# Will this change to a Trainium2 kernel pass its check?

The kernel runs 3 model parts in a row (loftr, citri, dsdec) on the 8 cores of one Trainium2 chip. It is written with Tile and Bass and kept as a source tree under src/, which a build step joins into one file. The check builds it, runs it in the instruction-level simulator with the race detector on, and compares the outputs with a reference. The source before the change passes.

## The change

~~~diff
--- a/src/citri/finish.py
+++ b/src/citri/finish.py
@@ -11,12 +11,13 @@
         wait(v, m)
         marks.append(s.dve(v.tensor_tensor(k["xdT"][:, part, :], k["xdT"][:, part, :], k["x48"][:, :, :], ALU.add)))
     return marks
-def own_scaled(k, s):
-    s.pool(k.nc.gpsimd.tensor_tensor(k["yls"][:, :], k["yb"][:, :], k["ls"][:, :], ALU.mult))
-def own_rows(k, s):
-    g = k.nc.gpsimd
-    wait(g, s.pool(g.tensor_tensor(k["yls"][:, :], k["yls"][:, :], k["sig"][:, :], ALU.mult)))
+def own(k, s, gate):
+    v = k.nc.vector
+    m = s.dve(v.tensor_tensor(k["yls"][:, :], k["yb"][:, :], k["ls"][:, :], ALU.mult))
+    wait(v, m, gate)
+    m = s.dve(v.tensor_tensor(k["yls"][:, :], k["yls"][:, :], k["sig"][:, :], ALU.mult))
+    wait(v, m)
     x = k["y0p"][:, :].unsqueeze(1).to_broadcast([128, 2, 512])
-    s.pool(g.tensor_tensor(k["y1"][:, :].rearrange("p (h c) -> p h c", h=2), k["yls"][:, :].rearrange("p (h c) -> p h c", h=2),
-                           x, ALU.add))
+    return s.dve(v.tensor_tensor(k["y1"][:, :].rearrange("p (h c) -> p h c", h=2),
+                                 k["yls"][:, :].rearrange("p (h c) -> p h c", h=2), x, ALU.add))
 
--- a/src/citri/mlp.py
+++ b/src/citri/mlp.py
@@ -23,10 +23,17 @@
         m = s.dve(nc.vector.tensor_reduce(k["hsum32"][:, part], k["hidc"][:, part, :], AX.X, ALU.add))
     wait(nc.vector, m)
     return marks, s.dve(nc.vector.tensor_copy(k["hsum"][:, :], k["hsum32"][:, :]))
-def down(k, s, hidden):
+def sums(k, s, ready):
+    nc, ps = k.nc, k.bank16(TURN)[0:HIDDEN, 0:128]
+    wait(nc.tensor, ready)
+    wait(nc.vector, s.pe(nc.tensor.transpose(ps, k["hsum"][:, :], k["ident"][:, :])))
+    return s.dve(nc.vector.tensor_copy(k["msg_hsum"][:, :], ps))
+def down(k, s, hidden, meanwhile):
     nc, done = k.nc, []
     for piece, (bank, lo, n) in enumerate(DOWN):
         out, cols = k.bank(bank)[:, 0:n], slice(lo, lo + n)
+        if piece == 1:
+            meanwhile()
         if piece < 2:
             add_bias(k, out, "citri_b_down0", lo // 512, cols=slice(lo % 512, lo % 512 + n))
         for i in range(HIDDEN):
--- a/src/citri/plan.py
+++ b/src/citri/plan.py
@@ -18,7 +18,9 @@
         Slot("hidc", (128, HIDDEN, 128), BF16, w, 4096, "up", "down"),
         Slot("hsum", (128, HIDDEN), BF16, c, 2752, "up", "up"),
         Slot("hsum32", (128, HIDDEN), F32, c, 4192, "up", "up"),
-        Slot("land_hsum", (128, 8, HIDDEN), BF16, c, 6432, "load", "pool"),
+        Slot("msg_hsum", (HIDDEN, 128), BF16, w, 24768, "up", "up"),
+        Slot("land_hsum", (128, 128), BF16, c, 6432, "load", "pool"),
+        Slot("parts", (128, 8, HIDDEN), BF16, w, 25024, "pool", "pool"),
         Slot("mean", (128, CHUNKS), F32, c, 2784, "pool", "pool"),
         Slot("yb", (128, 1024), BF16, w, 8192, "down", "citri_out"),
         Slot("y1", (128, 1024), BF16, w, 10240, "citri_out", "y1_out"),
@@ -27,7 +29,7 @@
         Slot("y0p", (128, 512), BF16, w, 12576, "conv", "citri_out"),
         Slot("ls", (128, 1024), BF16, w, 16896, "down", "citri_out"),
         Slot("sig", (128, 1024), BF16, w, 18944, "own_gate", "citri_out"),
-        Slot("yls", (128, 1024), BF16, w, 20992, "kept", "citri_out"),
+        Slot("yls", (128, 1024), BF16, w, 20992, "own_gate", "citri_out"),
         Slot("y48s", (128, CHUNKS, KEPT), BF16, w, 23552, "down", "down"),
         Slot("x48s", (128, HALF, KEPT), BF16, w, 24320, "handover", "conv"),
         Slot("x48", (128, HALF, KEPT), BF16, w, 29696, "load", "kept"),
--- a/src/citri/pool.py
+++ b/src/citri/pool.py
@@ -5,11 +5,14 @@
 MEAN, SQUEEZE, EXCITE, ROWS = 0, 1, 3, (0, 3)
 def run(k, s):
     nc, v = k.nc, k.nc.vector
+    ps = k.bank16(SQUEEZE)[:, 0:128]
+    wait(v, s.pe(nc.tensor.transpose(ps, k["land_hsum"][:, :], k["ident"][:, :])))
+    wait(nc.tensor, s.dve(v.tensor_copy(k["parts"][:, :, :].rearrange("p r i -> p (r i)"), ps)))
     parts = k.bank(MEAN)[:, 0:8 * CHUNKS].rearrange("p (c r) -> p c r", r=8)
     for c in range(CHUNKS):
         for i in range(HIDDEN):
             m = nc.tensor.matmul(parts[:, c, :], k[f"w_down{i // 4}"][:, i % 4, 128 * c:128 * c + 128],
-                                 k["land_hsum"][:, :, i], start=i == 0, stop=i == HIDDEN - 1, skip_group_check=True)
+                                 k["parts"][:, :, i], start=i == 0, stop=i == HIDDEN - 1, skip_group_check=True)
     last = s.pe(m)
     wait(v, last)
     m = s.dve(v.tensor_reduce(k["mean"][:, :], parts, AX.X, ALU.add))
@@ -37,5 +40,6 @@
         cols = slice(512 * half, 512 * half + 512)
         add_bias(k, k.bank(bank), "citri_b_ex0", half)
         wait(nc.scalar, s.pe(nc.tensor.matmul(k.bank(bank), k["squeezed"][:, :], k["w_ex"][:, cols], start=False, stop=True)))
-        s.act(nc.scalar.activation(k["sig"][:, cols], k.bank(bank), ACT.Sigmoid))
+        m = s.act(nc.scalar.activation(k["sig"][:, cols], k.bank(bank), ACT.Sigmoid))
+    return m
 
--- a/src/citri/run.py
+++ b/src/citri/run.py
@@ -1,19 +1,12 @@
-from src.citri import finish, mlp
+from src.citri import mlp
 from src.common import warm
 from src.common.names import ACT
 from src.common.sync import Section
 def hidden(k):
-    with Section(k, "citri_mlp", pe="hTc hidc yb ident pick bias2 w_up0 w_up1 w_up2 w_up3 w_down0 w_down1 w_down2 w_down3 "
+    with Section(k, "citri_mlp", pe="hTc hidc hsum yb ident pick bias2 w_up0 w_up1 w_up2 w_up3 w_down0 w_down1 w_down2 w_down3 "
                                     "b2 b3 b4 b5 b6 b7",
-                 act="hidc vecs2 primed half b2 b3 b4 b5", dve="hidc hsum32 yb y48s b2 b5 b6 b7") as s:
+                 act="hidc vecs2 primed half b2 b3 b4 b5", dve="hidc hsum32 hsum yb y48s b2 b5 b6 b7") as s:
         marks, sums = mlp.up(k, s)
         warm.prime(k, s, ACT.Sigmoid)
-        s.early(sums, "hsum")
-        mlp.kept(k, s, mlp.down(k, s, marks))
-def own_scaled(k):
-    with Section(k, "citri_own_scaled", pool="yb ls yls") as s:
-        finish.own_scaled(k, s)
-def own_rows(k):
-    with Section(k, "citri_own_rows", pool="yls sig y0p y1") as s:
-        finish.own_rows(k, s)
+        mlp.kept(k, s, mlp.down(k, s, marks, lambda: s.early(mlp.sums(k, s, sums), "msg_hsum")))
 
--- a/src/common/exchange.py
+++ b/src/common/exchange.py
@@ -11,8 +11,8 @@
     links.wait_inc(links.sems[-1], k.nc.gpsimd.remote_dma_broadcast_local_sem_inc, acquire_for_writing=[mine],
                    block_collective=last)
     links.wait_inc(links.sems[sem], inc, acquire=[out])
-def gather(k, sem, out, mine, last=False):
-    _broadcast(k, sem, out, mine, last, repeat="R p f -> S p R f")
+def gather(k, sem, out, mine, pattern="R p f -> S p R f", last=False):
+    _broadcast(k, sem, out, mine, last, repeat=pattern)
 def scatter(k, sem, out, mine, pattern="R p S f -> S p R f", last=False):
     _broadcast(k, sem, out, mine, last, rearrange=pattern)
 def arms(k):
--- a/src/dsdec/run.py
+++ b/src/dsdec/run.py
@@ -3,6 +3,7 @@
 from src.common.names import ACT
 from src.common.sync import Section
 from src.dsdec import absorb, cache, context, ffn, fresh, merge, project, scores
+PIECES = range(12, 15)
 LATS = " ".join(f"lat{b}" for b in range(6))
 def turn_cache(k, name, numbers, engines=("act", "dve")):
     with Section(k, name, **cache.touched(numbers, engines)) as s:
@@ -15,31 +16,29 @@
         absorb.fill(k, s, *names)
 def query(k):
     with Section(k, "dsdec_query",
-                 pe="land_hsum w_sq mean16 squeezed w_ex sqT ones ident hT1 w_qd0 w_qd1 w_kv qn ukT qnT qr lat3 lat4 "
+                 pe="ones land_hsum parts w_sq mean16 squeezed w_ex sqT ident hT1 w_qd0 w_qd1 w_kv qn ukT qnT qr lat5 "
                     "b0 b1 b2 b3 b4 b5 b6 b7",
                  act="vecs2 squeezed gate xdT sqT qnT msg_q latT b1 b2 b5 b6",
-                 dve="mean vecs2 mean16 gate gls y48 x48 xdT hT1 small qn kvs turns qc qs qr msg_q b0 b1 b3 b4 b7",
+                 dve="parts mean vecs2 mean16 gate gls y48 x48 xdT hT1 small qn kvs turns qc qs qr msg_q b0 b1 b3 b4 b7",
                  pool="small half") as s:
         last, gate = pool.run(k, s)
         s.early(last, "w_down0 w_down1 w_down2 w_down3")
-        m = ()
-        for i in (7, 8, 9):
-            m = cache.piece(k, s, i, "act", m, bank=2)
-            warm.spin(k, 2, bank=5)
-        warm.spin(k, 4, bank=5)
+        cache.piece(k, s, 11, "act", bank=2)
+        warm.spin(k, 3, bank=5)
         absorb.run(k, s, *project.run(k, s, finish.kept(k, s, gate)))
 def wait_for_queries(k):
-    lists = cache.touched(range(10, 15))
+    lists = cache.touched(PIECES)
     with Section(k, "dsdec_wait", pe=lists["pe"] + " pick bias2 squeezed w_ex xsel b0 b1 b3",
-                 act=lists["act"] + " primed half b0 b3", dve=lists["dve"] + " xdT xsel xs b1") as s:
-        pool.rows(k, s)
-        s.early(("act", s.count["act"]), "sig")
+                 act=lists["act"] + " primed half b0 b3", dve=lists["dve"] + " xdT xsel xs yb ls yls sig y0p b1") as s:
+        gate = pool.rows(k, s)
+        s.early(gate, "sig")
         warm.prime(k, s, ACT.Exp)
         merge.residual(k, s)
-        cache.pieces(k, s, range(10, 15))
+        s.early(finish.own(k, s, gate), "y1")
+        cache.pieces(k, s, PIECES)
 def score(k):
     with Section(k, "dsdec_score", pe="ones q32 qd latT rotT new newT rotn rotnT ident b0 b1 b2 b3",
-                 act="land_q land_k junk q32 p small b2", pool="land_q qd small half",
+                 act="land_q land_k junk q32 qd p small b2", pool="small half",
                  dve="land_q land_k q32 small turns kc ks rotn g_c new newT rotnT dots owner spread b1 b2 b3") as s:
         ready, dense = scores.operands(k, s)
         new = fresh.normed(k, s)
--- a/src/dsdec/scores.py
+++ b/src/dsdec/scores.py
@@ -11,7 +11,7 @@
     q32 = k["q32"][:, :, :, :].rearrange("p c (i t) x -> p t c i x", t=2)
     even = s.dve(nc.vector.tensor_copy(q32[:, 0, :, :, 0:16], halves[:, 0]))
     odd = s.act(nc.scalar.copy(q32[:, 1, :, :, 16:32], halves[:, 1]))
-    dense = s.pool(nc.gpsimd.tensor_copy(k["qd"][:, :, :].rearrange("p c (j x) -> p c j x", x=16), land.rearrange("p x c j -> p c j x")))
+    dense = s.act(nc.scalar.copy(k["qd"][:, :, :].rearrange("p c (j x) -> p c j x", x=16), land.rearrange("p x c j -> p c j x")))
     return (even, odd), dense
 def past(k, s, t, ready):
     nc, out = k.nc, k.bank(PAST)[0:ROWS, :]
--- a/src/loftr/run.py
+++ b/src/loftr/run.py
@@ -25,7 +25,7 @@
         query.run(k, s)
 def middle(k):
     with Section(k, "loftr_middle",
-                 pe="land_state ident sx qT mixa mixb mixT xa xb pick bias x2na x2nb h2T hidT xT_lo xT_hi un lat2 lat3 ones vec_rows2 "
+                 pe="land_state ident sx qT mixa mixb mixT xa xb pick bias x2na x2nb h2T hidT xT_lo xT_hi un lat4 lat5 ones vec_rows2 "
                     "b0 b1 b2 b3 b4 b5 b6 b7",
                  act="primed half sx mixT x2a x2b vecs h2T hidT xT_hi edges cstat un hTc vecs2 latT b0 b1 b2 b3 b4 b5 b6 b7",
                  dve="sx inv mixa mixb mixT stats statsb stat_a stat_b x2na x2nb vecs h2T x2a x2b ident taps diag_a xT_lo edges "
@@ -37,8 +37,8 @@
         def piece(*numbers, bank=None):
             for i in numbers:
                 pieces.append(cache.piece(k, s, i, "act", pieces[-1] if pieces else (), bank))
-        mixed = mix.run(k, s, state_in, lambda *read: (attn_out.start(k, *state_in, *read), piece(4), warm.spin(k, 2, bank=6)))
-        h2, x2 = attn_out.run(k, s, mixed, lambda: (warm.spin(k, 3, bank=6), piece(5), warm.spin(k, 3, bank=6)))
+        mixed = mix.run(k, s, state_in, lambda *read: (attn_out.start(k, *state_in, *read), piece(8), warm.spin(k, 2, bank=6)))
+        h2, x2 = attn_out.run(k, s, mixed, lambda: (warm.spin(k, 3, bank=6), piece(9), warm.spin(k, 3, bank=6)))
         hidden = mlp.up(k, s, h2)
         taps.by_dve(k, s, 0)
         diag = taps.by_dve(k, s, 1)
@@ -58,7 +58,7 @@
         last = conv.convolve(k, s, 3)
         s.early(last, "diag_b")
         warm.spin(k, 3, bank=4)
-        piece(6, bank=5)
+        piece(10, bank=5)
         warm.spin(k, 3, bank=4)
         conv.turned(k, s, *conv.normed(k, s, first, last))
         for mark in (turned, y["b", 1]):
--- a/src/schedule.py
+++ b/src/schedule.py
@@ -28,7 +28,7 @@
     k.stream.group("vectors_early", nc.scalar, vectors.rows(k, "vec_rows", vectors.EARLY))
     k.stream.group("taps", nc.scalar, vectors.taps(k))
     k.stream.group("bias_early", nc.scalar, vectors.bias_rows(k, range(4)))
-    k.stream.run("stream_loftr", loftr_load.weights(k, "w_v", "w_q", "w_o") + dsdec_load.cache(k)[0:3])
+    k.stream.run("stream_loftr", loftr_load.weights(k, "w_v", "w_q", "w_o") + dsdec_load.cache(k)[0:5])
     k.stream.group("vectors_late", nc.sync, vectors.rows(k, "vec_rows2", vectors.LATE) + vectors.bias_rows(k, range(4, 8)))
     k.stream.group("tables", nc.sync, consts.rest(k, table) + dsdec_load.constants(k))
     loftr_load.fills(k)
@@ -54,10 +54,10 @@
     k.stream.pause("land_state")
     up, down = loftr_load.weights(k, "w_mup", "w_mdown")
     lat = dsdec_load.cache(k)
-    k.stream.run("stream_loftr2", [up, lat[3], down, *lat[4:]])
+    k.stream.run("stream_loftr2", [up, down, *lat[5:]])
     k.stream.run("stream_citri", citri_load.weights(k))
     loftr.queries(k)
-    dsdec.turn_cache(k, "cache_a", range(0, 4))
+    dsdec.turn_cache(k, "cache_a", range(0, 8))
     loftr.middle(k)
     rows_from_first(k, 2, k["x48"][:, :, :].rearrange("p c t -> p (c t)"), k["x48s"][:, :, :].rearrange("p c t -> p (c t)"))
     rows_to_first(k, 4, [(lambda r: k.rows0[r], k["y0a"][:, :]), (lambda r: k.tail0[r], k["y0b"][0:32, :])], [k.rows0, k.tail0])
@@ -65,26 +65,23 @@
         k.nc.scalar.dma_start(out=k["y0p"][64 * odd:64 * odd + 64, :], in_=k["y0a"][odd::2, :])
     k.stream.run("stream_query", citri_load.scale(k) + dsdec_load.early(k))
     citri.hidden(k)
-    gather(k, 1, k["land_hsum"][:, :, :], k["hsum"][:, :])
+    gather(k, 1, k["land_hsum"][:, :], k["msg_hsum"][:, :], "R p f -> S (R p) f")
     dsdec.fill(k, "hT1", "sqT", "msg_q", "q32", "p32")
     rows_from_first(k, 3, k["y48"][:, :, :].rearrange("p c t -> p (c t)"), k["y48s"][:, :, :].rearrange("p c t -> p (c t)"), last=True)
     k.stream.pause("y48")
-    k.stream.run("stream_middle", dsdec_load.middle(k))
+    k.stream.run("stream_middle", dsdec_load.middle(k) + dsdec_load.late(k))
 def last_layer(k):
-    citri.own_scaled(k)
     dsdec.turn_uk(k)
     dsdec.query(k)
     dsdec.fill(k, "xs", "mixTd", "hidTd")
     scatter(k, 0, k["land_q"][:, :, :], k["msg_q"][:, :, :])
     scatter(k, 1, k["land_k"][:, :, :], k["kvs"][:, :], "R (S j) f -> S j R f")
     dsdec.wait_for_queries(k)
-    citri.own_rows(k)
     rows_to_first(k, 7, [(lambda r: k.rows1[r, 0::2, :], k["y1"][0:64, :]), (lambda r: k.rows1[r, 1::2, :], k["y1"][64:128, :])], [k.rows1])
     k.stream.pause("land_q")
-    k.stream.run("stream_late", dsdec_load.late(k))
+    k.stream.run("stream_last", dsdec_load.last(k))
     store(k, k.outs[0][0:1024, :], k.rows0.rearrange("r p f -> (r p) f"))
     store(k, k.outs[0][1024:1280, :], k.tail0.rearrange("r p f -> (r p) f"))
-    k.stream.run("stream_last", dsdec_load.last(k))
     dsdec.score(k)
     dsdec.attend(k)
     scatter(k, 2, k["land_c"][:, :, :], k["msg_c"][:, :, :])
~~~

## Review

The change moves the hidden sums through a transpose, moves finish.own to the vector engine, and reorders streams and cache pieces. How do Section, early and wait in sync.py order the tiles declared in the pe, act, dve and pool lists?

~~~text
$ cat -n src/common/sync.py | sed -n '1,36p'
1	ENGINES = ("pe", "act", "dve", "pool")
2	def lines(tc):
3	    return {e: tc.alloc_semaphore(f"line_{e}") for e in ENGINES}
4	class Section:
5	    def __init__(self, k, name, **uses):
6	        self.k, self.uses, self.done = k, uses, {}
7	        self.count = dict.fromkeys(ENGINES, 0)
8	        self.guard = k.tc.tile_critical(name=name, done=self.done)
9	    def __enter__(self):
10	        self.guard.__enter__()
11	        return self
12	    def __exit__(self, *error):
13	        if error[0] is None:
14	            for e, names in self.uses.items():
15	                assert self.count[e], f"{e} has no mark"
16	                self.early((self.k.lines[e], self.count[e]), names)
17	            assert all(e in self.uses for e in ENGINES if self.count[e]), "an engine's tensors are not listed"
18	        return self.guard.__exit__(*error)
19	    def early(self, mark, names):
20	        mark = (self.k.lines.get(mark[0], mark[0]), mark[1]) if isinstance(mark[0], str) else mark
21	        self.done.setdefault(mark, []).extend(self.k[n][:] for n in names.split())
22	    def _mark(self, engine, inst):
23	        self.count[engine] += 1
24	        inst.then_inc(self.k.lines[engine], 1)
25	        return self.k.lines[engine], self.count[engine]
26	    def pe(self, inst):
27	        return self._mark("pe", inst)
28	    def act(self, inst):
29	        return self._mark("act", inst)
30	    def dve(self, inst):
31	        return self._mark("dve", inst)
32	    def pool(self, inst):
33	        return self._mark("pool", inst)
34	def wait(engine, *marks):
35	    for sem, count in marks:
36	        engine.wait_ge(sem, count)
~~~

Sync.py answered: lines 14 to 17 require at least one mark on every listed engine, and line 16 hands each listed tile over at the last count of each engine that lists it; early can add other marks. Which docs pages and lines state the rules of tile_critical, its done marks and its tile lists?

~~~text
$ grep -rnE 'done=|tile_critical' docs
(library or docs, not printed)
~~~

The grep pointed to docs/trainium-docs/programming-models/02-tile.md lines 118 to 160 for critical sections. What do those lines require of done marks?

~~~text
$ cat -n docs/trainium-docs/programming-models/02-tile.md | sed -n '116,166p'
(library or docs, not printed)
~~~

The docs page answered for sections with done=: a tile listed under several values counts as finished once all of them are reached, and an increment of a listed semaphore is held until the count of the section before it is full. Which lat slots does cache.piece use for pieces 8 to 14?

~~~text
$ cat -n src/dsdec/cache.py | sed -n '1,47p'
1	from src.common import warm
2	from src.common.sync import wait
3	from src.dsdec.config import LATC, OWN_HEADS, PASTC, ROT, SEQS
4	BANK, SPIN = {"dve": 6, "act": 7}, 4
5	PIECES = [(b, c) for b in range(SEQS) for c in range(0, LATC, 2)] + [(b, LATC) for b in range(0, SEQS, 2)]
6	def piece(k, s, i, engine, last=(), bank=None):
7	    nc, (b, c) = k.nc, PIECES[i]
8	    rows = ROT if c == LATC else 128
9	    ps = k.bank16(bank or BANK[engine])[0:rows, :].rearrange("p (x s e) -> p x s e", x=2, s=PASTC)
10	    wait(nc.tensor, *last)
11	    for x in range(2):
12	        for n in range(PASTC):
13	            source = k["rot"][:, b + x, n, :] if c == LATC else k[f"lat{b}"][:, n, 128 * (c + x):128 * (c + x) + 128]
14	            m = nc.tensor.transpose(ps[:, x, n, :], source, k["ident"][:, :])
15	    m = s.pe(m)
16	    out = k["rotT"][:, b:b + 2, :] if c == LATC else k["latT"][:, b, c:c + 2, :]
17	    ps = ps.rearrange("p x s e -> p x (s e)")
18	    if engine == "act":
19	        wait(nc.scalar, m)
20	        return (s.act(nc.scalar.copy(out, ps)),)
21	    wait(nc.vector, m)
22	    return (s.dve(nc.vector.tensor_copy(out, ps)),)
23	def pieces(k, s, numbers, engines=("act", "dve")):
24	    last = dict.fromkeys(engines, ())
25	    for n, i in enumerate(numbers):
26	        engine = engines[n % len(engines)]
27	        last[engine] = piece(k, s, i, engine, last[engine])
28	        warm.spin(k, 2, bank=SPIN)
29	    return last
30	def touched(numbers, engines=("act", "dve")):
31	    out = {"pe": {"ident", "ones", f"b{SPIN}"}}
32	    for n, i in enumerate(numbers):
33	        (b, c), engine = PIECES[i], engines[n % len(engines)]
34	        out["pe"] |= {"rot" if c == LATC else f"lat{b}", f"b{BANK[engine]}"}
35	        out.setdefault(engine, set()).update({"rotT" if c == LATC else "latT", f"b{BANK[engine]}"})
36	    return {engine: " ".join(sorted(names)) for engine, names in out.items()}
37	def keys_up(k, s):
38	    nc, marks = k.nc, []
39	    for h in range(OWN_HEADS):
40	        ps = k.bank16(BANK["act"] - h)[:, 0:512]
41	        for c in range(LATC):
42	            m = nc.tensor.transpose(ps[:, 128 * c:128 * c + 128], k["w_uk"][:, c, h, :], k["ident"][:, :])
43	        marks.append(s.pe(m))
44	    wait(nc.scalar, marks[1])
45	    s.act(nc.scalar.copy(k["ukT"][:, 0, :], k.bank16(BANK["act"])[:, 0:512]))
46	    wait(nc.vector, marks[1])
47	    s.dve(nc.vector.tensor_copy(k["ukT"][:, 1, :], k.bank16(BANK["act"] - 1)[:, 0:512]))
~~~

Cache.py answered: pieces 0 to 11 run per sequence, two per lat slot, and 12 to 14 use rot, one per pair of sequences, so 8 and 9 read lat4, and 10 and 11 read lat5 as relisted. Which bank is TURN in citri/mlp.py, which banks do up, DOWN and kept use, and what orders them?

~~~text
$ cat -n src/citri/mlp.py | sed -n '1,50p'
1	from src.citri.config import CHUNKS, HIDDEN, KEPT
2	from src.common.names import ACT, ALU, AX
3	from src.common.sync import wait
4	from src.common.vectors import add_bias, of
5	UP = (2, 3, 4, 5)
6	DOWN, TURN = ((6, 0, 512), (7, 512, 256), (2, 768, 256)), 5
7	def up(k, s):
8	    nc, marks = k.nc, []
9	    for group, bank in enumerate(UP):
10	        out = k.bank(bank)
11	        for q in range(4):
12	            for c in range(CHUNKS):
13	                m = nc.tensor.matmul(out[:, 128 * q:128 * q + 128], k[f"w_up{group}"][:, c, 128 * q:128 * q + 128],
14	                                     k["hTc"][:, c, :].rearrange("p (i t) -> p t i", t=2), start=c == 0, stop=c == CHUNKS - 1, skip_group_check=True)
15	        wait(nc.scalar, s.pe(m))
16	        for q in range(4):
17	            i = 4 * group + q
18	            m = s.act(nc.scalar.activation(k["hidc"][:, i, :], out[:, 128 * q:128 * q + 128], ACT.Gelu_apprx_tanh,
19	                                           bias=of(k, "citri_b_up0", i)))
20	        marks.append(m)
21	        part = slice(4 * group, 4 * group + 4)
22	        wait(nc.vector, m)
23	        m = s.dve(nc.vector.tensor_reduce(k["hsum32"][:, part], k["hidc"][:, part, :], AX.X, ALU.add))
24	    wait(nc.vector, m)
25	    return marks, s.dve(nc.vector.tensor_copy(k["hsum"][:, :], k["hsum32"][:, :]))
26	def down(k, s, hidden):
27	    nc, done = k.nc, []
28	    for piece, (bank, lo, n) in enumerate(DOWN):
29	        out, cols = k.bank(bank)[:, 0:n], slice(lo, lo + n)
30	        if piece < 2:
31	            add_bias(k, out, "citri_b_down0", lo // 512, cols=slice(lo % 512, lo % 512 + n))
32	        for i in range(HIDDEN):
33	            if piece == 0 and i % 4 == 0:
34	                wait(nc.tensor, hidden[i // 4])
35	            if piece == 2 and i == 0:
36	                add_bias(k, out, "citri_b_down0", 1, cols=slice(lo % 512, lo % 512 + n))
37	            m = nc.tensor.matmul(out, k["hidc"][:, i, :], k[f"w_down{i // 4}"][:, i % 4, cols], start=False,
38	                                 stop=i == HIDDEN - 1)
39	        wait(nc.vector, s.pe(m))
40	        done.append(s.dve(nc.vector.tensor_copy(k["yb"][:, cols], out)))
41	    return done
42	def kept(k, s, done):
43	    nc, rows = k.nc, slice(64, 64 + KEPT)
44	    ps = k.bank16(TURN)[:, 0:CHUNKS * KEPT].rearrange("p (c t) -> p c t", c=CHUNKS)
45	    for c in range(CHUNKS):
46	        if c in (0, 4, 6):
47	            wait(nc.tensor, done[(c - 2) // 2 if c else 0])
48	        m = nc.tensor.transpose(ps[:, c, :], k["yb"][rows, 128 * c:128 * c + 128], k["ident"][rows, rows])
49	    wait(nc.vector, s.pe(m))
50	    return s.dve(nc.vector.tensor_copy(k["y48s"][:, :, :], ps))
~~~

Citri/mlp.py line 6 makes TURN bank 5. Hazard: kept at lines 46 to 48 waits done[0] before writing bank 5, and sums puts its bank 5 read after done[0], so nothing seen orders them. Does add_bias in vectors.py add a PE wait?

~~~text
$ cat -n src/common/vectors.py | sed -n '24,53p'
24	def of(k, name, i=0, count=1):
25	    at = i
26	    for n, rows in ROWS.items():
27	        if n == name:
28	            break
29	        at += rows
30	    tile, at = ("vecs", at) if name in EARLY else ("vecs2", at - FIRST)
31	    return k[tile][:, at:at + count]
32	def add_bias(k, out, name, i=0, rows=128, cols=slice(0, 512)):
33	    r = BIAS.index((name, 512 * i))
34	    return k.nc.tensor.matmul(out, k["pick"][:, r % 4, 0:rows], k[table(r)][:, cols], start=True, stop=False)
35	def table(r):
36	    return "bias" if r < 4 else "bias2"
37	def rows(k, slot, names):
38	    out, at = [], 0
39	    for name in names:
40	        source = k.ins["citri_b_sq0" if name == "spare" else name][:].rearrange("(r c) -> r c", c=128)
41	        out.append((slot, k[slot][at:at + ROWS[name], :], source))
42	        at += ROWS[name]
43	    return out
44	def bias_rows(k, which):
45	    return [(table(r), k[table(r)][r % 4:r % 4 + 1, :], k.ins[BIAS[r][0]][BIAS[r][1]:BIAS[r][1] + 512].rearrange("(r c) -> r c", r=1))
46	            for r in which]
47	def taps(k):
48	    return [("tap_rows", k["tap_rows"][0:TAPS, :], k.ins["citri_taps0"][:, :].rearrange("j (c e) -> (j c) e", e=128))]
49	def turn(k, s, rows, source, out, bank, *ready):
50	    nc, turned = k.nc, k.bank16(bank)
51	    wait(nc.tensor, *ready)
52	    wait(nc.vector, s.pe(nc.tensor.transpose(turned[:, 0:rows], k[source][0:rows, :], k["ident"][0:rows, 0:rows])))
53	    return s.dve(nc.vector.tensor_copy(k[out][:, :], turned[:, 0:rows]))
~~~

Lines 32 to 34 answered: add_bias is a bare matmul without a wait, so the bank 5 hazard stays open and likely fires. Which docs lines say how the race detector judges two engines touching PSUM?

~~~text
$ grep -rnE '[Rr]ace detector|race detection|detect_race' docs
(library or docs, not printed)
~~~

The grep pointed to docs memories/02-psum.md lines 189 and 206; line 206 says that the simulator's race detector flags unordered accesses of one bank and quadrant by two engines, also where their bytes differ. Which exceptions do the lines around them give?

~~~text
$ cat -n docs/trainium-docs/memories/02-psum.md | sed -n '180,216p'
(library or docs, not printed)
~~~

Docs lines 183 to 206 answered: unordered accesses of one bank and quadrant by PE and DVE are flagged, and no exception covers bank 5 in partitions 0 to 15. Which banks and waits does citri/pool.py use after the new transpose, and what marks sig?

~~~text
$ cat -n src/citri/pool.py | sed -n '1,40p'
1	from src.citri.config import CHUNKS, HIDDEN
2	from src.common.names import ACT, ALU, AX
3	from src.common.sync import wait
4	from src.common.vectors import add_bias, of
5	MEAN, SQUEEZE, EXCITE, ROWS = 0, 1, 3, (0, 3)
6	def run(k, s):
7	    nc, v = k.nc, k.nc.vector
8	    parts = k.bank(MEAN)[:, 0:8 * CHUNKS].rearrange("p (c r) -> p c r", r=8)
9	    for c in range(CHUNKS):
10	        for i in range(HIDDEN):
11	            m = nc.tensor.matmul(parts[:, c, :], k[f"w_down{i // 4}"][:, i % 4, 128 * c:128 * c + 128],
12	                                 k["land_hsum"][:, :, i], start=i == 0, stop=i == HIDDEN - 1, skip_group_check=True)
13	    last = s.pe(m)
14	    wait(v, last)
15	    m = s.dve(v.tensor_reduce(k["mean"][:, :], parts, AX.X, ALU.add))
16	    wait(v, m)
17	    m = s.dve(v.scalar_tensor_tensor(k["mean16"][:, :], k["mean"][:, :], 1.0 / 1024, of(k, "citri_b_down0", 0, CHUNKS),
18	                                     ALU.mult, ALU.add))
19	    sq, ex = k.bank(SQUEEZE)[:, 0:1], k.bank(EXCITE)[:, 0:CHUNKS]
20	    wait(nc.tensor, m)
21	    for c in range(CHUNKS):
22	        m = nc.tensor.matmul(sq, k["w_sq"][:, c, :], k["mean16"][:, c:c + 1], start=c == 0, stop=c == CHUNKS - 1)
23	    wait(nc.scalar, s.pe(m))
24	    m = s.act(nc.scalar.activation(k["squeezed"][:, :], sq.to_broadcast([128, 128]), ACT.Relu, bias=of(k, "citri_b_sq0")))
25	    wait(nc.tensor, m)
26	    for c in range(CHUNKS):
27	        m = nc.tensor.matmul(ex[:, c:c + 1], k["w_ex"][:, 128 * c:128 * c + 128], k["squeezed"][:, 0:1], start=True, stop=True)
28	    wait(v, s.pe(m))
29	    m = s.dve(v.tensor_tensor(k["gate"][:, :], ex, of(k, "citri_b_ex0", 0, CHUNKS), ALU.add))
30	    wait(nc.scalar, m)
31	    m = s.act(nc.scalar.activation(k["gate"][:, :], k["gate"][:, :], ACT.Sigmoid))
32	    wait(v, m)
33	    return last, s.dve(v.tensor_tensor(k["gls"][:, :], k["gate"][:, :], of(k, "citri_ls0", 0, CHUNKS), ALU.mult))
34	def rows(k, s):
35	    nc = k.nc
36	    for half, bank in enumerate(ROWS):
37	        cols = slice(512 * half, 512 * half + 512)
38	        add_bias(k, k.bank(bank), "citri_b_ex0", half)
39	        wait(nc.scalar, s.pe(nc.tensor.matmul(k.bank(bank), k["squeezed"][:, :], k["w_ex"][:, cols], start=False, stop=True)))
40	        s.act(nc.scalar.activation(k["sig"][:, cols], k.bank(bank), ACT.Sigmoid))
~~~

Pool.py answered: the new transpose writes bank 1, and PE waits for the mark of the DVE copy out of it before SQUEEZE writes that bank again, and gate is the last ACT mark after both sig halves. Who waits for the dense copy in dsdec/scores.py, now that it is an ACT mark, and can the ACT order there block?

~~~text
$ cat -n src/dsdec/scores.py | sed -n '1,51p'
1	from src.common.names import ACT, ALU, AX
2	from src.common.sync import wait
3	from src.dsdec.config import LATC, OWN_HEADS, PARTS, ROT, ROWS, SCALE, SEQS
4	PAST, NEW = 2, 3
5	def part(k, name, c):
6	    return k[name][0:ROT, c] if c == LATC else k[name][:, c]
7	def operands(k, s):
8	    nc = k.nc
9	    land = k["land_q"][:, :, :].rearrange("p r (h c j) -> p (r h) c j", h=OWN_HEADS, c=PARTS)
10	    halves = land.rearrange("p x c (i t) -> p t c i x", t=2)
11	    q32 = k["q32"][:, :, :, :].rearrange("p c (i t) x -> p t c i x", t=2)
12	    even = s.dve(nc.vector.tensor_copy(q32[:, 0, :, :, 0:16], halves[:, 0]))
13	    odd = s.act(nc.scalar.copy(q32[:, 1, :, :, 16:32], halves[:, 1]))
14	    dense = s.pool(nc.gpsimd.tensor_copy(k["qd"][:, :, :].rearrange("p c (j x) -> p c j x", x=16), land.rearrange("p x c j -> p c j x")))
15	    return (even, odd), dense
16	def past(k, s, t, ready):
17	    nc, out = k.nc, k.bank(PAST)[0:ROWS, :]
18	    wait(nc.tensor, ready)
19	    for c in range(PARTS):
20	        for g in range(SEQS // 2):
21	            j = 2 * g + t
22	            cache = k["rotT"][:, j, :] if c == LATC else k["latT"][:, j, c, :]
23	            m = nc.tensor.matmul(out[32 * g:32 * g + 32, :], part(k, "q32", c)[:, j, :], cache, start=t + c == 0,
24	                                 stop=t == 1 and c == PARTS - 1, skip_group_check=True)
25	    return s.pe(m)
26	def new(k, s, *ready):
27	    nc, new = k.nc, k.bank(NEW)[0:ROWS, 0:SEQS]
28	    wait(nc.tensor, *ready)
29	    for c in range(PARTS):
30	        m = nc.tensor.matmul(new, part(k, "qd", c), k["rotnT"][:, :] if c == LATC else k["newT"][:, c, :], start=c == 0,
31	                             stop=c == PARTS - 1)
32	    return s.pe(m)
33	def softmax(k, s, past, new):
34	    v, a, small = k.nc.vector, k.nc.scalar, k["small"]
35	    out = k.bank(PAST)[0:ROWS, :]
36	    wait(v, past)
37	    top = s.dve(v.tensor_reduce(small[0:ROWS, 10:11], out, AX.X, ALU.max))
38	    wait(v, new)
39	    m = s.dve(v.tensor_tensor(k["dots"][:, :], k.bank(NEW)[0:ROWS, 0:SEQS], k["owner"][:, :], ALU.mult))
40	    wait(v, m)
41	    m = s.dve(v.tensor_reduce(small[0:ROWS, 9:10], k["dots"][:, :], AX.X, ALU.add))
42	    wait(v, top, m)
43	    m = s.dve(v.tensor_scalar(small[0:ROWS, 11:12], small[0:ROWS, 10:11], small[0:ROWS, 9:10], -SCALE, ALU.max, ALU.mult))
44	    wait(a, m)
45	    s.act(a.activation(k["p"][:, :], out, ACT.Exp, bias=small[0:ROWS, 11:12], scale=SCALE, accum_out=small[0:ROWS, 12:13]))
46	    m = s.act(a.activation(small[0:ROWS, 13:14], small[0:ROWS, 9:10], ACT.Exp, bias=small[0:ROWS, 11:12], scale=SCALE))
47	    wait(v, m)
48	    s.dve(v.tensor_scalar(k["spread"][:, :], k["owner"][:, :], small[0:ROWS, 13:14], None, ALU.mult))
49	    m = s.dve(v.tensor_tensor(small[0:ROWS, 14:15], small[0:ROWS, 12:13], small[0:ROWS, 13:14], ALU.add))
50	    wait(v, m)
51	    s.dve(v.reciprocal(small[0:ROWS, 15:16], small[0:ROWS, 14:15]))
~~~

Scores.py answered: new waits the dense mark at line 28 on PE, and the ACT copy stands behind odd with no wait of its own in the body. The bank 5 hazard is settled as unordered. Does the check report a race there?

## Verdict

1. The change adds sums between the first two pieces of down: PE transposes hsum into TURN, bank 5 (mlp.py line 6), and DVE copies it to msg_hsum.
2. Before, kept also used bank 5 (line 44). The last ACT mark of up, which down waits for on PE (line 34), covered the earlier use of that bank in up.
3. Now DVE runs the yb copy of piece 0 (done[0]), then the bank 5 copy, then the copy of piece 1 (done[1]). At c = 0 kept waits done[0], which precedes the bank 5 copy; the wait for done[1] comes at c = 4. Transposes 0 to 3 therefore write bank 5 with no wait on its reader. Matmuls of pieces 1 and 2 add no DVE wait, and add_bias (vectors.py line 34) is a bare matmul. Tile adds no waits between the instructions of a body (02-tile.md line 118), and 02-psum.md line 206 flags unordered accesses by bank and quadrant. This should fire.
4. Closed: pool.run reuses bank 1 behind a DVE mark that PE waits; gate follows both sig halves; new waits dense (scores.py line 28); pieces 8 to 11 match the relisted lat slots by cache.py line 5, and 12 to 14 read rot.
5. Open: acceptance of the pattern S (R p) f was not shown; merge.residual and the loftr plan were not read. These weigh less than step 3.

Forecast: data race.

## The check

~~~text
tile_stack_loftr_citri_dsdec.py: 47 modules, 1686 lines
E   concourse.bass_interp.WorkerRaceCondition: Worker process crashed during simulation: 1 (exit code 1), 2 (exit code 1), 3 (exit code 1), 4 (exit code 1), 5 (exit code 1), 6 (exit code 1), 7 (exit code 1), 8 (exit code 1)
E   Worker 1 raised bass_rust.PsumBankConflict: PSUM bank conflict (core 0): PE WRITE(bank5) and the earlier DVE READ(bank5) both use PSUM bank 5, partitions 0-31, and nothing orders them: the earlier instruction is DVE instruction #123 and engine PE is only synchronized with DVE instructions through #122. Two engines may not access one 2048-byte PSUM bank within the same 32-partition quadrant at the same time, reads included and whether or not their bytes overlap (here partitions 0-15 on DVE and 0-127 on PE): the bank is one single-ported RAM per partition and the hardware does not arbitrate. On trn2 the NEFF runs to completion and NRT reports TRAINIUM_NC_ERROR_TYPE_PSUM_COLLISION (NRT_EXEC_COMPLETED_WITH_ERR, code 1004), a colliding read can return corrupted data and a colliding Activation or DVE write is mostly dropped; measured for every pairing of a PE write, an Activation read or write and a DVE read or write in one block, clean across quadrants and across banks. Order the two with a semaphore wait, or put them on different banks. (neuron-cc's scheduler fences such pairs, in a 
E   Prior Instruction I-3498 : DVE TensorCopy wait:S[line_pe]>=59 out=[dt.bfloat16@timed_kernel/msg_hsum_172_set:[[128, 16], [1, 128]]] in=[dt.bfloat16@bank5_set:[[1024, 16], [1, 128]]]  update:S[line_dve]++1 layer=timed_kernel
E   Current Instruction I-3538 :  PE Matmult wait:S[line_dve]>=78 out=[dt.bfloat16@bank5_set:[[1024, 128], [1, 48]]] in=[dt.bfloat16@timed_kernel/ident_94_set+8256:[[128, 48], [1, 48]], dt.bfloat16@timed_kernel/yb_176_set+65536:[[1024, 48], [1, 128]]] start_tensor_calc=True stop_tensor_calc=True is_transpose=True tile_size=(64, 128) tile_position=(64, 0)  layer=timed_kernel
E   Prior READ AP: PhysicalAccessPattern(ap=[[1024, 16], [1, 128]], offset=0, dtype=dt.bfloat16, dynamic_ap_info=None, memref='bank5', memsetref='bank5_set', shape_register=None, bass_ap=None)
E   Current WRITE AP: PhysicalAccessPattern(ap=[[1024, 128], [1, 48]], offset=0, dtype=dt.bfloat16, dynamic_ap_info=None, memref='bank5', memsetref='bank5_set', shape_register=None, bass_ap=None)
E   Prior Instruction Traceback:
E     File "test_sim_stack_loftr_citri_dsdec.py", line 1161, in test_tile_stack_loftr_citri_dsdec
E       _rtest()
E     File "test_sim_stack_loftr_citri_dsdec.py", line 867, in test_tile_stack_loftr_citri_dsdec
E       _ret = tile_stack_loftr_citri_dsdec_kernel(tc, ins, outs)
E     File "src/main.py:18, in tile_stack_loftr_citri_dsdec_kernel
E       schedule__run(common_kernel__Kernel(tc, ins, outs, schedule__slots(), schedule__ORDER))
E     File "src/schedule.py:44, in schedule__run
E       schedule__first_layers(k)
E     File "src/schedule.py:67, in schedule__first_layers
E       citri_run__hidden(k)
E     File "src/citri/run.py:11, in citri_run__hidden
E       citri_mlp__kept(k, s, citri_mlp__down(k, s, marks, lambda: s.early(citri_mlp__sums(k, s, sums), "msg_hsum")))
E     File "src/citri/mlp.py:36, in citri_mlp__down
E       meanwhile()
E     File "src/citri/run.py:11, in <lambda>
E       citri_mlp__kept(k, s, citri_mlp__down(k, s, marks, lambda: s.early(citri_mlp__sums(k, s, sums), "msg_hsum")))
E     File "src/citri/mlp.py:30, in citri_mlp__sums
E       return s.dve(nc.vector.tensor_copy(k["msg_hsum"][:, :], ps))
E   Current Instruction Traceback:
E     File "test_sim_stack_loftr_citri_dsdec.py", line 1161, in test_tile_stack_loftr_citri_dsdec
E       _rtest()
E     File "test_sim_stack_loftr_citri_dsdec.py", line 867, in test_tile_stack_loftr_citri_dsdec
E       _ret = tile_stack_loftr_citri_dsdec_kernel(tc, ins, outs)
E     File "src/main.py:18, in tile_stack_loftr_citri_dsdec_kernel
E       schedule__run(common_kernel__Kernel(tc, ins, outs, schedule__slots(), schedule__ORDER))
E     File "src/schedule.py:44, in schedule__run
E       schedule__first_layers(k)
E     File "src/schedule.py:67, in schedule__first_layers
E       citri_run__hidden(k)
E     File "src/citri/run.py:11, in citri_run__hidden
E       citri_mlp__kept(k, s, citri_mlp__down(k, s, marks, lambda: s.early(citri_mlp__sums(k, s, sums), "msg_hsum")))
E     File "src/citri/mlp.py:55, in citri_mlp__kept
E       m = nc.tensor.transpose(ps[:, c, :], k["yb"][rows, 128 * c:128 * c + 128], k["ident"][rows, rows])
E   (The other workers' errors are in this exception's `raised`, and on stderr.)
1 failed
~~~

## Finding the cause

The run answered: the detector names the DVE copy to msg_hsum, instruction 123, against a PE transpose of kept into bank 5, synchronized only through 122. How do sums, down and kept stand in the changed mlp.py?

~~~text
$ cat -n src/citri/mlp.py | sed -n '24,57p'
24	    wait(nc.vector, m)
25	    return marks, s.dve(nc.vector.tensor_copy(k["hsum"][:, :], k["hsum32"][:, :]))
26	def sums(k, s, ready):
27	    nc, ps = k.nc, k.bank16(TURN)[0:HIDDEN, 0:128]
28	    wait(nc.tensor, ready)
29	    wait(nc.vector, s.pe(nc.tensor.transpose(ps, k["hsum"][:, :], k["ident"][:, :])))
30	    return s.dve(nc.vector.tensor_copy(k["msg_hsum"][:, :], ps))
31	def down(k, s, hidden, meanwhile):
32	    nc, done = k.nc, []
33	    for piece, (bank, lo, n) in enumerate(DOWN):
34	        out, cols = k.bank(bank)[:, 0:n], slice(lo, lo + n)
35	        if piece == 1:
36	            meanwhile()
37	        if piece < 2:
38	            add_bias(k, out, "citri_b_down0", lo // 512, cols=slice(lo % 512, lo % 512 + n))
39	        for i in range(HIDDEN):
40	            if piece == 0 and i % 4 == 0:
41	                wait(nc.tensor, hidden[i // 4])
42	            if piece == 2 and i == 0:
43	                add_bias(k, out, "citri_b_down0", 1, cols=slice(lo % 512, lo % 512 + n))
44	            m = nc.tensor.matmul(out, k["hidc"][:, i, :], k[f"w_down{i // 4}"][:, i % 4, cols], start=False,
45	                                 stop=i == HIDDEN - 1)
46	        wait(nc.vector, s.pe(m))
47	        done.append(s.dve(nc.vector.tensor_copy(k["yb"][:, cols], out)))
48	    return done
49	def kept(k, s, done):
50	    nc, rows = k.nc, slice(64, 64 + KEPT)
51	    ps = k.bank16(TURN)[:, 0:CHUNKS * KEPT].rearrange("p (c t) -> p c t", c=CHUNKS)
52	    for c in range(CHUNKS):
53	        if c in (0, 4, 6):
54	            wait(nc.tensor, done[(c - 2) // 2 if c else 0])
55	        m = nc.tensor.transpose(ps[:, c, :], k["yb"][rows, 128 * c:128 * c + 128], k["ident"][rows, rows])
56	    wait(nc.vector, s.pe(m))
57	    return s.dve(nc.vector.tensor_copy(k["y48s"][:, :, :], ps))
~~~

The lines answered: sums reads bank 5 at line 30 behind done[0], while kept at line 54 waits done[0] for its first four transposes and done[1] just from chunk 4. Does waiting done[1] before chunk 0 remove the conflict, and does the rest of the change then pass?

The message names a PE write and an earlier DVE read of bank 5: the copy to msg_hsum (mlp.py line 30, DVE instruction 123) and the first transpose of kept (line 55). TURN is bank 5 for both. In DVE order done[0], the yb copy of piece 0, comes first, then the copy of line 30 that meanwhile() at line 36 adds, then done[1]. The wait of line 54 at chunk 0 is for done[0], printed as line_dve at 78, and leaves PE synchronized with DVE instructions through 122, one short of 123. The matmuls of pieces 1 and 2 carry no DVE wait. The line of the change that set it off is the call of meanwhile() ahead of piece 1. A wait for done[1] at chunk 0 covers the copy, as done[1] follows it on DVE.

~~~diff
--- a/src/citri/mlp.py
+++ b/src/citri/mlp.py
@@ -50,8 +50,8 @@
     nc, rows = k.nc, slice(64, 64 + KEPT)
     ps = k.bank16(TURN)[:, 0:CHUNKS * KEPT].rearrange("p (c t) -> p c t", c=CHUNKS)
     for c in range(CHUNKS):
-        if c in (0, 4, 6):
-            wait(nc.tensor, done[(c - 2) // 2 if c else 0])
+        if c in (0, 6):
+            wait(nc.tensor, done[2 if c else 1])
         m = nc.tensor.transpose(ps[:, c, :], k["yb"][rows, 128 * c:128 * c + 128], k["ident"][rows, rows])
     wait(nc.vector, s.pe(m))
     return s.dve(nc.vector.tensor_copy(k["y48s"][:, :, :], ps))
~~~

The bank 5 conflict should be gone, since PE waits for the mark of done[1], which DVE reaches after its read of bank 5. The check likely passes; the residual risk is in parts that this run did not reach, such as the later sections of the change.

~~~text
tile_stack_loftr_citri_dsdec.py: 47 modules, 1686 lines
Relative error of output 0 in the simulator: 2.714e-03
Relative error of output 1 in the simulator: 3.326e-03
Relative error of output 2 in the simulator: 4.614e-03
1 passed
~~~

## Why

The change adds sums to src/citri/mlp.py, which uses TURN, PSUM bank 5, as kept also does. On DVE the order becomes the yb copy of piece 0 (done[0]), the copy from bank 5 into msg_hsum, then the yb copy of piece 1 (done[1]). The first transpose of kept wrote bank 5 after a wait for done[0] on line_dve. The run reported PsumBankConflict: the DVE read was instruction 123, and PE was synchronized with DVE through 122. The patch put the wait for done[1] ahead of that transpose; the check then passed, which bears the mechanism out. To carry away: the wait ahead of kept's first bank 5 write held where its mark came after the last earlier read of that bank, and failed where a DVE read came after the mark.

Read before the verdict: src/common/sync.py:1-36, docs/trainium-docs/programming-models/02-tile.md:116-166, src/dsdec/cache.py:1-47, src/citri/mlp.py:1-50, src/common/vectors.py:24-53, docs/trainium-docs/memories/02-psum.md:180-216, src/citri/pool.py:1-40, src/dsdec/scores.py:1-51.
